# Will this change to a Trainium2 kernel pass its check?

The kernel runs 3 model parts in a row (internvit, dcn, santa) on the 8 cores of one Trainium2 chip. It is written with Tile and Bass and kept as a source tree under src/, which a build step joins into one file. The check builds it, runs it in the instruction-level simulator with the race detector on, and compares the outputs with a reference. The source before the change passes.

## The change

~~~diff
--- a/src/internvit/ln1.py
+++ b/src/internvit/ln1.py
@@ -2,6 +2,7 @@
 from src.internvit import config as cfg
 from src.common.types import ACT, ALU, LOG_EXP, P
 DVE_COPIES = (3, 6)
+EARLY = 4
 def statistics(k, v):
     nc, ins, c = k.nc, k.ins, k.c
     with k.flows.section("vit_statistics") as f:
@@ -12,6 +13,9 @@
         f.finish(e, v.pk0, v.vrow)
         for b, n in enumerate("qkv"):
             f.finish(f.load(f.sp, k.sems.w[b], v.wraw[:, b], ins[cfg.N + "w_" + n].rearrange("(k p) c -> p k c", p=P)), v.wraw)
+        v.loaded = [x_load(k, f, v, b) for b in range(EARLY)]
+        for b in range(EARLY):
+            f.finish(v.loaded[b], v.xs)
         for i in range(2):
             own = f.load(f.sp, k.sems.own[1], v.xo[64 * i : 64 * i + 64, :], ins[cfg.N + "x"][bass.ds(k.spid * cfg.OWN + cfg.HALF * i, cfg.OWN), :])
         f.finish(own, v.xo)
@@ -36,11 +40,13 @@
     p = f.dve.tick(nc.vector.memset(v.ka[64:128, :, :], 0.0))
     f.dve.wait(p)
     f.finish(f.dve.tick(nc.vector.memset(v.ka[64:65, :, :], 1.0)), v.ka)
+def x_load(k, f, v, b):
+    return f.load(f.sp, k.sems.x[b], v.xs[:, b, :], k.ins[cfg.N + "x"][b * P : (b + 1) * P, :])
 def xs_loads(k, f, v):
     f.dve.tick(k.nc.vector.tensor_copy(v.mrs[:], v.mrall[:]))
     there = (f.dve.sem, f.dve.n, f.dve.section)
     f.sp.wait(there)
-    v.loaded = [f.load(f.sp, k.sems.x[b], v.xs[:, b, :], k.ins[cfg.N + "x"][b * P : (b + 1) * P, :]) for b in range(8)]
+    v.loaded += [x_load(k, f, v, b) for b in range(EARLY, 8)]
     f.dve.wait(there)
 class Norm1:
     def __init__(self, k, f, v, banks):
--- a/src/internvit/mlp.py
+++ b/src/internvit/mlp.py
@@ -1,13 +1,14 @@
 from src.internvit import config as cfg
 from src.internvit.feed import Up, down
 from src.internvit.norm2 import Half
+from src.common.pe import warm
 from src.common.types import ALU, GELU, wide
 def first(k, v, m):
     nc, pp = k.nc, k.arena.pp
     with k.flows.section("vit_mlp_a") as f:
         b = Half(k, f, v, m, "B", pp[3][:, 1, 0:128], f.pool)
         o = b.project(pp[3][:, 0, :].rearrange("p (k q) -> p k q", k=8))
-        k.stream.issue(f, "sd2", o)
+        k.stream.issue(f, "sd1", o)
         f.finish(o, v.gotB, k.stream.slot("wo0"), k.stream.slot("wo1"))
         b.residual()
         up = Up(k, f, m, "A")
@@ -42,13 +43,14 @@
         f.pool.wait(up.done[3])
         f.finish(f.pool.tick(k.nc.gpsimd.memset(flag[:], 1.0)), flag)
         d = down(k, f, m, pp[3], up.out, range(8))
+        warm(k, pp[2][:, 0, :], 20)
+        f.end(pp[2], k.c.ones, lanes=("pe",))
         f.finish(d, m.hid, pp[3], *(k.stream.slot(f"down{j}") for j in range(2)))
         f.finish(up.done[3], m.hB, *(k.stream.slot(f"up{j}") for j in range(4)))
         f.finish(up.out[3], k.late.cols, pp[0], pp[1])
 def second_down(k, m):
     with k.flows.section("vit_down_b") as f:
         done = down(k, f, m, k.arena.pp[3], None, range(8, 16))
-        k.stream.issue(f, "sd3", done)
         share(k, f, m, "B", k.arena.pp[3], done, None, 2)
 def share(k, f, m, h, pair, done, carried, first):
     nc = k.nc
--- a/src/santa/down.py
+++ b/src/santa/down.py
@@ -18,20 +18,17 @@
         if core >= 6:
             f.finish(free[n], part)
     return z, (free[14], free[15])
-def reduce(k, s, d):
-    nc, pp = k.nc, k.arena.pp
-    with k.flows.section("santa_reduce") as f:
+def reduce(k, s, d, i):
+    nc, pp, got = k.nc, k.arena.pp, (s.got0, s.got1)[i]
+    with k.flows.section(f"santa_reduce{i}") as f:
         for b, (n, y2) in enumerate(((128, s.y2a), (64, s.y2b))):
-            t, bank = slice(b * P, b * P + n), pp[b]
-            for i, got in enumerate((s.got0, s.got1)):
-                o = bank[:n, i, 0:P]
-                for r in range(8):
-                    nc.tensor.matmul(o, got[:, r, t], k.c.ident[:], start=r == 0, stop=False)
-                ins = nc.tensor.matmul(o, d.y1T[:, i, t], k.c.ident[:], start=False, stop=True)
-            z = f.pe.tick(ins)
+            t, o = slice(b * P, b * P + n), pp[i][:n, b, 0:P]
+            for r in range(8):
+                nc.tensor.matmul(o, got[:, r, t], k.c.ident[:], start=r == 0, stop=False)
+            z = f.pe.tick(nc.tensor.matmul(o, d.y1T[:, i, t], k.c.ident[:], start=False, stop=True))
             f.dve.wait(z)
-            m = f.dve.tick(nc.vector.tensor_add(y2[:n, :].rearrange("p (i c) -> p i c", i=2), bank[:n, :, 0:P], s.bd[:n, :].rearrange("p (i c) -> p i c", i=2)))
-            f.finish(m, y2, bank)
-        f.finish(m, s.bd)
-        f.finish(z, s.got0, s.got1, d.y1T, k.c.ident)
+            m = f.dve.tick(nc.vector.tensor_add(y2[:n, i, :], o, s.bd[:n, i * P : (i + 1) * P]))
+            f.finish(m, y2)
+        f.finish(m, s.bd, pp[i])
+        f.finish(z, got, d.y1T, k.c.ident)
 
--- a/src/santa/mlp.py
+++ b/src/santa/mlp.py
@@ -6,11 +6,12 @@
     with k.flows.section("santa_mlp") as f:
         rows = spread(k, f, s, pp[2])
         warm(k, pp[3][:, 1, :], 16)
-        norm = Norm(k, f, s, rows)
+        norm = Norm(k, f, s, rows, pp[2])
         hid = up(k, f, s, norm, [pp[i // 2][:, i % 2, :].rearrange("p (m q) -> p m q", m=2) for i in range(4)])
-        f.sp.wait(norm.h[3])
+        k.stream.issue(f, "sd3", norm.h[1])
+        f.pe.wait(norm.last)
         z, last = down(k, f, s, hid, [pp[2 + i // 2][:, i % 2, :] for i in range(4)])
-        f.finish(hid[-1], pp[0], pp[1], s.tt, s.mr, s.mv, s.rs, s.yall, s.st3all, k.tail.cols, k.c.eps5, k.c.ones)
+        f.finish(hid[-1], pp[0], pp[1], s.tt, s.mv, s.rs, s.yall, s.st3all, k.tail.cols, k.c.eps5, k.c.ones)
         f.finish(last[0], pp[2], pp[3])
         f.finish(last[1], pp[2], pp[3])
         f.finish(z, s.hid, s.h, k.c.identf, *(k.stream.slot(f"s{n}{j}") for n in "ud" for j in range(4)))
--- a/src/santa/plan.py
+++ b/src/santa/plan.py
@@ -2,8 +2,8 @@
 PLACES = {
     "part0": ([8, 192], BF16, 51200),
     "part1": ([8, 192], BF16, 54272),
-    "y2a": ([256], BF16, 57344),
-    "y2b": ([256], BF16, 57856),
+    "y2a": ([2, 128], BF16, 57344),
+    "y2b": ([2, 128], BF16, 57856),
     "bd": ([256], BF16, 72640),
 }
 OVER_UP = {
@@ -13,7 +13,6 @@
     "st3all": ([8, 3, 6], F32, 12288),
     "tt": ([4, 192], F32, 16384),
     "h": ([16, 192], BF16, 19456),
-    "mr": ([2, 192], F32, 25600),
     "hid": ([8, 192], BF16, 27136),
     "mv": ([3, 2], F32, 30208),
     "rs": ([3], F32, 30240),
@@ -21,5 +20,5 @@
 ROWS_Y0A = {"y0a": ([4, 1024], BF16, 0)}
 ROWS_Y0B = {"every0": ([8, 512], BF16, 0)}
 ROWS_Y1 = {"every1": ([8, 4, 256], BF16, 0)}
-ROWS_Y2 = {"every2": ([8, 256], BF16, 0), "every3": ([8, 256], BF16, 4096)}
+ROWS_Y2 = {f"every2{h}{i}": ([8, 128], BF16, 2048 * (2 * i + "ab".index(h))) for i in range(2) for h in "ab"}
 
--- a/src/santa/up.py
+++ b/src/santa/up.py
@@ -15,19 +15,17 @@
         for b in range(3):
             col = s.mv[:, b, 0:1] if i == 0 else s.rs[:, b : b + 1]
             ins = nc.tensor.matmul(bank[:, i, 64 * b : 64 * b + 64], col.broadcast_to([P, P]), c.identf[:, 1::2], start=b == 0, stop=b == 2, skip_group_check=True)
-    m = f.pe.tick(ins)
-    f.dve.wait(m)
-    return f.dve.tick(nc.vector.tensor_copy(s.mr[:], bank[:, :, 0:192]))
+    return f.pe.tick(ins)
 class Norm:
-    def __init__(self, k, f, s, spread):
-        self.k, self.f, self.s, self.spread, self.h = k, f, s, spread, {}
+    def __init__(self, k, f, s, spread, rows):
+        self.k, self.f, self.s, self.spread, self.rows, self.h = k, f, s, spread, rows, {}
     def block(self, j):
         k, f, s, nc = self.k, self.f, self.s, self.k.nc
         t = s.tt[:, j % 4, :]
         f.dve.wait(self.spread, self.h.get(j - 4))
-        m = f.dve.tick(nc.vector.tensor_tensor(t, s.yall[:, j // 2, j % 2, :], s.mr[:, 0, :], ALU.subtract))
+        m = f.dve.tick(nc.vector.tensor_tensor(t, s.yall[:, j // 2, j % 2, :], self.rows[:, 0, 0:192], ALU.subtract))
         f.dve.wait(m)
-        m = f.dve.tick(nc.vector.tensor_tensor(t, t, s.mr[:, 1, :], ALU.mult))
+        m = self.last = f.dve.tick(nc.vector.tensor_tensor(t, t, self.rows[:, 1, 0:192], ALU.mult))
         f.act.wait(m)
         self.h[j] = f.act.tick(nc.scalar.activation(s.h[:, j, :], t, ACT.Identity, bias=k.tail.col(cfg.N + "b_m", j), scale=k.tail.col(cfg.N + "g_m", j)))
 def up(k, f, s, norm, banks):
--- a/src/schedule.py
+++ b/src/schedule.py
@@ -31,7 +31,7 @@
     k.tail = Pack(k, dcn.COLUMNS + santa.COLUMNS, d.pk2, d.cols2)
     k.pid, k.spid = k.nc.vector.partition_id(), k.nc.sync.partition_id()
     return v, m, d, s
-def store(k, s, i):
+def store(k, s, i, part=0):
     o = k.outs[i]
     rows = lambda out, in_: k.nc.sync.dma_start(out=out, in_=in_, cond=k.spid == 0)
     if i == 0:
@@ -42,10 +42,10 @@
         for b in range(4):
             rows(o.rearrange("(b p) (r c) -> b p r c", p=P, r=8)[b], s.every1[:, :, b, :])
     else:
-        rows(o[0:P, :].rearrange("p (r c) -> p r c", r=8), s.every2[:])
-        rows(o[P:192, :].rearrange("p (r c) -> p r c", r=8), s.every3[0:64])
+        for h, a, n in (("a", 0, P), ("b", P, 64)):
+            rows(o[a : a + n, :].rearrange("p (r m c) -> m p r c", r=8, m=2)[part], getattr(s, f"every2{h}{part}")[0:n])
 def arrivals(v, m, d, s):
-    return [v.mrall, v.gotA, v.gotB, *(getattr(m, n + h) for n in "hg" for h in "AB"), d.yT, d.flags, d.x1allA, d.d2gotA, d.x1allB, d.d2gotB, d.stallA, d.stallB, d.h2allA, d.h2allB, s.st3all, s.yall, s.every0, s.every1, s.got0, s.got1, s.every2, s.every3]
+    return [v.mrall, v.gotA, v.gotB, *(getattr(m, n + h) for n in "hg" for h in "AB"), d.yT, d.flags, d.x1allA, d.d2gotA, d.x1allB, d.d2gotB, d.stallA, d.stallB, d.h2allA, d.h2allB, s.st3all, s.yall, s.every0, s.every1, s.got0, s.got1, *(getattr(s, f"every2{h}{i}") for i in range(2) for h in "ab")]
 def pair(line, out, mine):
     line.landed(line.to_sibling(out, mine), out)
 def run(k):
@@ -73,12 +73,12 @@
             line.landed(line.swap(getattr(d, "d2got" + h)[:], getattr(d, "d2p" + h)[:], "R p s c -> s p R c"), getattr(d, "d2got" + h)[:])
         vmlp.second_down(k, m)
         pair(line, m.gB[:], m.sB[:])
-        vmlp.total(k, m, "B")
         cross1.run(k, d)
         for h in "AB":
             for n, pattern in (("stall", "R p b c -> S p R b c"), ("h2all", "R p c -> S p R c")):
                 t, src = getattr(d, n + h), getattr(d, n[:2] + h)
                 line.landed(line.gather(t[:], src[:], pattern), t[:])
+        vmlp.total(k, m, "B")
         finish.run(k, d, m, s)
         line.landed(line.gather(s.st3all[:], d.st3[:], "R p b c -> S p R b c"), s.st3all[:])
         line.landed(line.gather(s.yall[:], d.y1T[:], "R p m t -> S p R m t"), s.yall[:])
@@ -87,10 +87,12 @@
         smlp.run(k, s)
         store(k, s, 0)
         store(k, s, 1)
-        line.landed(line.swap(s.got0[:], s.part0[:], "R p s t -> s p R t"), s.got0[:])
-        line.landed(line.swap(s.got1[:], s.part1[:], "R p s t -> s p R t"), s.got1[:])
-        reduce(k, s, d)
-        line.to_first(lambda r: s.every2[:, r], s.y2a[:], s.every2)
-        line.to_first(lambda r: s.every3[0:64, r], s.y2b[0:64], s.every3)
-        store(k, s, 2)
+        for i, (got, part) in enumerate(((s.got0, s.part0), (s.got1, s.part1))):
+            line.landed(line.swap(got[:], part[:], "R p s t -> s p R t"), got[:])
+            reduce(k, s, d, i)
+            for h, n, y2 in (("a", P, s.y2a), ("b", 64, s.y2b)):
+                every = getattr(s, f"every2{h}{i}")
+                line.to_first(lambda r: every[0:n, r], y2[0:n, i], every)
+        for i in range(2):
+            store(k, s, 2, i)
 
~~~

## Review

The diff makes the issue in vit_mlp_a stop at "sd1" instead of "sd2", moves the issue of "sd3" from vit_down_b to santa_mlp, and drops an f.sp.wait in src/santa/mlp.py. Which lines of src/ define the stream, its slots and its groups, and at which points is each group issued?

~~~text
$ grep -rnE 'stream|"sd[0-9]|class Stream|def issue|def slot' src
src/internvit/norm2.py:15:        w = [k.stream.view("wo0"), k.stream.view("wo1")]
src/internvit/feed.py:10:        w = [k.stream.view(f"up{g // 2 * 2 + i}") for i in range(2)]
src/internvit/feed.py:26:        w = k.stream.view(f"down{j // 4}")
src/internvit/mlp.py:10:        k.stream.issue(f, "sd2", o)
src/internvit/mlp.py:11:        f.finish(o, v.gotB, k.stream.slot("wo0"), k.stream.slot("wo1"))
src/internvit/mlp.py:26:        f.finish(up.done[3], m.hA, *(k.stream.slot(f"up{j}") for j in range(4)))
src/internvit/mlp.py:45:        f.finish(d, m.hid, pp[3], *(k.stream.slot(f"down{j}") for j in range(2)))
src/internvit/mlp.py:46:        f.finish(up.done[3], m.hB, *(k.stream.slot(f"up{j}") for j in range(4)))
src/internvit/mlp.py:51:        k.stream.issue(f, "sd3", done)
src/internvit/mlp.py:64:    f.finish(done, m.hid, *(k.stream.slot(f"down{j}") for j in range(first, 4)))
src/internvit/half_b.py:38:        f.finish(o, k.stream.slot("wo0"), k.stream.slot("wo1"))
src/internvit/enter.py:11:        k.stream.issue(f, "su0")
src/schedule.py:21:    k.stream.plan(vit.loads(ins) + dcn.loads(ins) + santa.loads(ins), [*range(19), 0, 1, 6])
src/dcn/cross0.py:22:        m = product(k, f, self.z[0], k.stream.view("c0"), self.rhs, 8)
src/dcn/cross0.py:33:        m = product(k, f, self.z[1], k.stream.view("d1"), self.rhs, 8)
src/dcn/cross0.py:40:        w = k.stream.view("d23", 0)
src/dcn/cross0.py:75:        f.finish(b.hidden, d.yT, k.stream.slot("c0"), k.stream.slot("d1"))
src/dcn/cross0.py:76:        f.finish(b.shared, k.stream.slot("d23"), k.c.ident)
src/dcn/finish.py:35:        w3 = k.stream.view("d23", 1)
src/dcn/finish.py:62:        f.finish(z, d.h2allA, d.h2allB, k.stream.slot("d23"))
src/dcn/weights.py:6:        w = k.stream.view(key)
src/dcn/weights.py:7:        k.stream.ready(f.dve, key)
src/dcn/weights.py:9:        f.finish(m, k.stream.slot(key))
src/dcn/cross1.py:11:            z = product(k, f, z1, k.stream.view("c1"), lambda j: x1all[:, j // 2, j % 2, :], 16)
src/dcn/cross1.py:43:        f.finish(z, k.stream.slot("c1"))
src/common/stream.py:1:class Stream:
src/common/stream.py:11:    def slot(self, key):
src/common/stream.py:19:    def issue(self, flow, upto, credit=None):
src/common/kernel.py:5:from src.common.stream import Stream
src/common/kernel.py:13:        self.stream = Stream(self.tc, self.arena)
src/santa/down.py:4:    w = [k.stream.view(f"sd{j}") for j in range(4)]
src/santa/mlp.py:16:        f.finish(z, s.hid, s.h, k.c.identf, *(k.stream.slot(f"s{n}{j}") for n in "ud" for j in range(4)))
src/santa/up.py:35:    w = [k.stream.view(f"su{j}") for j in range(4)]
~~~

The grep showed class Stream at src/common/stream.py line 1 with issue at line 19, and the issues: "su0" in enter.py line 11, "sd2" in mlp.py line 10, "sd3" in mlp.py line 51. How does issue choose the loads for "upto", which semaphore and ring place does each load take, and what does the credit argument guard?

~~~text
$ cat -n src/common/stream.py | sed -n '1,60p'
1	class Stream:
2	    def __init__(self, tc, arena):
3	        self.arena = arena
4	        self.sems = [tc.alloc_semaphore(f"slot_{i}") for i in range(len(arena.ring))]
5	        self.keys, self.loads, self.slots, self.marks = [], {}, {}, {}
6	        self.next = 0
7	    def plan(self, loads, slots):
8	        for (key, parts), slot in zip(loads, slots, strict=True):
9	            self.keys.append(key)
10	            self.loads[key], self.slots[key] = parts, slot
11	    def slot(self, key):
12	        return self.arena.ring[self.slots[key]]
13	    def view(self, key, part=0):
14	        at = 0
15	        for i, (_, (a, b)) in enumerate(self.loads[key]):
16	            if i == part:
17	                return self.slot(key)[:, at : at + a * b].rearrange("p (a b) -> p a b", a=a)
18	            at += a * b
19	    def issue(self, flow, upto, credit=None):
20	        flow.sp.wait(credit)
21	        last = self.keys.index(upto)
22	        while self.next <= last:
23	            key = self.keys[self.next]
24	            for part, (src, _) in enumerate(self.loads[key]):
25	                self.marks[key] = flow.load(flow.sp, self.sems[self.slots[key]], self.view(key, part), src)
26	            flow.finish(self.marks[key], self.slot(key))
27	            self.next += 1
28	    def ready(self, lane, key):
29	        lane.wait(self.marks[key])
~~~

issue loops from self.next up to the key, one semaphore per slot, and schedule.py line 21 ends the slot list with 0, 1, 6. Which keys of santa.loads fall there is not printed. From src/santa/down.py line 4, which takes views sd0 to sd3: which wait does its matmul loop make on each load, and what do the returned ticks stand for?

~~~text
$ cat -n src/santa/down.py | sed -n '1,38p'
1	from src.common.types import P
2	def down(k, f, s, hid, banks):
3	    nc, free, marks = k.nc, {}, {}
4	    w = [k.stream.view(f"sd{j}") for j in range(4)]
5	    for n in range(16):
6	        i, core = n // 8, n % 8
7	        m, bank = 2 * core + i, banks[n % 4][:, 0:192]
8	        f.pe.wait(free.get(n - 4))
9	        for j in range(8):
10	            f.pe.wait(hid[j])
11	            ins = nc.tensor.matmul(bank, w[j // 2][:, j % 2, m * P : (m + 1) * P], s.hid[:, j, :], start=j == 0, stop=j == 7)
12	        z = f.pe.tick(ins)
13	        part = (s.part0, s.part1)[i]
14	        lane = (f.dve, f.act)[n % 2]
15	        lane.wait(z)
16	        copy = nc.vector.tensor_copy if n % 2 == 0 else nc.scalar.copy
17	        free[n] = lane.tick(copy(part[:, core, :], bank))
18	        if core >= 6:
19	            f.finish(free[n], part)
20	    return z, (free[14], free[15])
21	def reduce(k, s, d):
22	    nc, pp = k.nc, k.arena.pp
23	    with k.flows.section("santa_reduce") as f:
24	        for b, (n, y2) in enumerate(((128, s.y2a), (64, s.y2b))):
25	            t, bank = slice(b * P, b * P + n), pp[b]
26	            for i, got in enumerate((s.got0, s.got1)):
27	                o = bank[:n, i, 0:P]
28	                for r in range(8):
29	                    nc.tensor.matmul(o, got[:, r, t], k.c.ident[:], start=r == 0, stop=False)
30	                ins = nc.tensor.matmul(o, d.y1T[:, i, t], k.c.ident[:], start=False, stop=True)
31	            z = f.pe.tick(ins)
32	            f.dve.wait(z)
33	            m = f.dve.tick(nc.vector.tensor_add(y2[:n, :].rearrange("p (i c) -> p i c", i=2), bank[:n, :, 0:P], s.bd[:n, :].rearrange("p (i c) -> p i c", i=2)))
34	            f.finish(m, y2, bank)
35	        f.finish(m, s.bd)
36	        f.finish(z, s.got0, s.got1, d.y1T, k.c.ident)
~~~

The loads and marks of an issue go through the flow helpers. From f.finish, f.end, f.load, section, landed, to_first and the warm call in the diff: in which files and at which lines of src/ are those defined, and where is the loads function of each part?

~~~text
$ grep -rnE 'def (finish|end|load|loads|section|landed|to_first|warm|swap|gather|wait|tick|spread|down|share|total)\b|class ' src
src/internvit/config.py:13:def loads(ins):
src/internvit/norm2.py:4:class Half:
src/internvit/norm2.py:40:    def finish(self):
src/internvit/feed.py:3:class Up:
src/internvit/feed.py:22:def down(k, f, m, pair, hid, blocks=range(16)):
src/internvit/mlp.py:53:def share(k, f, m, h, pair, done, carried, first):
src/internvit/mlp.py:65:def total(k, m, h):
src/internvit/attend.py:6:class Attend:
src/internvit/qkv.py:3:class Project:
src/internvit/qkv.py:36:    def spread(self, i, half, bank, m):
src/internvit/ln1.py:45:class Norm1:
src/dcn/config.py:5:def loads(ins):
src/dcn/cross0.py:12:class HalfCross:
src/dcn/cross0.py:38:    def share(self):
src/common/params.py:2:class Pack:
src/common/params.py:9:    def load(self, f, lane, sem):
src/common/arena.py:13:class Arena:
src/common/flow.py:4:class Lane:
src/common/flow.py:7:    def tick(self, ins):
src/common/flow.py:11:    def wait(self, *marks):
src/common/flow.py:16:class Flow:
src/common/flow.py:21:    def load(self, lane, sem, out, in_):
src/common/flow.py:25:    def finish(self, mark, *tensors):
src/common/flow.py:27:    def end(self, *tensors, lanes=ENGINES):
src/common/flow.py:31:class Flows:
src/common/flow.py:38:    def section(self, name):
src/common/stream.py:1:class Stream:
src/common/exchange.py:5:class Line:
src/common/exchange.py:11:    def gather(self, out, mine, pattern):
src/common/exchange.py:17:    def swap(self, out, mine, pattern):
src/common/exchange.py:26:    def to_first(self, slot, mine, every):
src/common/exchange.py:38:    def landed(self, arrival, *tiles):
src/common/exchange.py:40:class Exchange:
src/common/pe.py:2:def warm(k, bank, n):
src/common/kernel.py:6:class Kernel:
src/santa/down.py:2:def down(k, f, s, hid, banks):
src/santa/config.py:5:def loads(ins):
src/santa/up.py:3:def spread(k, f, s, bank):
src/santa/up.py:21:class Norm:
src/build.py:43:class Module:
(42 lines in all)
~~~

down lines 5 to 12 wait on free and hid[j] and on no stream mark; the grep placed Flow, Lane and Flows in src/common/flow.py. The diff puts the sd3 issue in santa_mlp, the section of that loop. What do finish, end and section do to order a load before a reader of the same section, and one of a later section?

~~~text
$ cat -n src/common/flow.py | sed -n '1,60p'
1	from contextlib import contextmanager
2	ENGINES = ("pe", "act", "dve", "pool", "sp")
3	SETS = 3
4	class Lane:
5	    def __init__(self, eng, sem, section):
6	        self.eng, self.sem, self.section, self.n, self.seen = eng, sem, section, 0, {}
7	    def tick(self, ins):
8	        ins.then_inc(self.sem, 1)
9	        self.n += 1
10	        return (self.sem, self.n, self.section)
11	    def wait(self, *marks):
12	        for mark in marks:
13	            if mark is not None and mark[2] == self.section and self.seen.get(id(mark[0]), 0) < mark[1]:
14	                self.seen[id(mark[0])] = mark[1]
15	                self.eng.wait_ge(mark[0], mark[1])
16	class Flow:
17	    def __init__(self, done, lanes, section):
18	        self.done, self.lanes, self.section, self.loads = done, lanes, section, {}
19	        for name, lane in lanes.items():
20	            setattr(self, name, lane)
21	    def load(self, lane, sem, out, in_):
22	        lane.eng.dma_start(out=out, in_=in_).then_inc(sem, 16)
23	        self.loads[sem] = self.loads.get(sem, 0) + 16
24	        return (sem, self.loads[sem], self.section)
25	    def finish(self, mark, *tensors):
26	        self.done.setdefault(mark[:2], []).extend(t[:] for t in tensors)
27	    def end(self, *tensors, lanes=ENGINES):
28	        for name in lanes:
29	            if self.lanes[name].n:
30	                self.finish((self.lanes[name].sem, self.lanes[name].n), *tensors)
31	class Flows:
32	    def __init__(self, tc):
33	        nc = tc.nc
34	        self.tc, self.count = tc, 0
35	        self.engines = dict(pe=nc.tensor, act=nc.scalar, dve=nc.vector, pool=nc.gpsimd, sp=nc.sync)
36	        self.sems = [{e: tc.alloc_semaphore(f"{e}{i}") for e in ENGINES} for i in range(SETS)]
37	    @contextmanager
38	    def section(self, name):
39	        sems = self.sems[self.count % SETS]
40	        self.count += 1
41	        done = {}
42	        flow = Flow(done, {e: Lane(self.engines[e], sems[e], self.count) for e in ENGINES}, self.count)
43	        with self.tc.tile_critical(name=name, done=done):
44	            yield flow
45	            for lane in flow.lanes.values():
46	                if lane.n:
47	                    done.setdefault((lane.sem, lane.n), [])
48	            for sem, n in flow.loads.items():
49	                done.setdefault((sem, n), [])
~~~

flow.py lines 25 and 26 record a mark in done and make no wait; lines 12 to 15 show waits come from Lane.wait. What happens at a section's border, in tile_critical, was not shown. From the issue on norm.h[1] beside up() in the diff: which waits does up in src/santa/up.py put on PE before down, and does one of them meet a slot semaphore?

~~~text
$ cat -n src/santa/up.py | sed -n '1,60p'
1	from src.santa import config as cfg
2	from src.common.types import ACT, ALU, GELU, P
3	def spread(k, f, s, bank):
4	    nc, c = k.nc, k.c
5	    for b in range(3):
6	        ins = nc.vector.bn_aggr(s.mv[:, b, :], s.st3all[:, :, b, :])
7	    m = f.dve.tick(ins)
8	    f.act.wait(m)
9	    r = f.act.tick(nc.scalar.activation(s.rs[:], s.mv[:, :, 1], ACT.Ln, bias=c.eps5[:]))
10	    f.act.wait(r)
11	    r = f.act.tick(nc.scalar.activation(s.rs[:], s.rs[:], ACT.Exp, scale=-0.5))
12	    nc.scalar.preload_act_table_set(GELU)
13	    f.pe.wait(m, r)
14	    for i in range(2):
15	        for b in range(3):
16	            col = s.mv[:, b, 0:1] if i == 0 else s.rs[:, b : b + 1]
17	            ins = nc.tensor.matmul(bank[:, i, 64 * b : 64 * b + 64], col.broadcast_to([P, P]), c.identf[:, 1::2], start=b == 0, stop=b == 2, skip_group_check=True)
18	    m = f.pe.tick(ins)
19	    f.dve.wait(m)
20	    return f.dve.tick(nc.vector.tensor_copy(s.mr[:], bank[:, :, 0:192]))
21	class Norm:
22	    def __init__(self, k, f, s, spread):
23	        self.k, self.f, self.s, self.spread, self.h = k, f, s, spread, {}
24	    def block(self, j):
25	        k, f, s, nc = self.k, self.f, self.s, self.k.nc
26	        t = s.tt[:, j % 4, :]
27	        f.dve.wait(self.spread, self.h.get(j - 4))
28	        m = f.dve.tick(nc.vector.tensor_tensor(t, s.yall[:, j // 2, j % 2, :], s.mr[:, 0, :], ALU.subtract))
29	        f.dve.wait(m)
30	        m = f.dve.tick(nc.vector.tensor_tensor(t, t, s.mr[:, 1, :], ALU.mult))
31	        f.act.wait(m)
32	        self.h[j] = f.act.tick(nc.scalar.activation(s.h[:, j, :], t, ACT.Identity, bias=k.tail.col(cfg.N + "b_m", j), scale=k.tail.col(cfg.N + "g_m", j)))
33	def up(k, f, s, norm, banks):
34	    nc = k.nc
35	    w = [k.stream.view(f"su{j}") for j in range(4)]
36	    def mul(m, j):
37	        return nc.tensor.matmul(banks[m // 2][:, m % 2, 0:192], w[j // 4][:, j % 4, m * P : (m + 1) * P], s.h[:, j, :], start=j == 0 and m % 2 == 0, stop=j == 15, skip_group_check=True)
38	    for j in range(12):
39	        norm.block(j)
40	        f.pe.wait(norm.h[j])
41	        for m in range(8):
42	            mul(m, j)
43	    for j in range(12, 16):
44	        norm.block(j)
45	    out = []
46	    for bank in range(4):
47	        for m in (2 * bank, 2 * bank + 1):
48	            for j in range(12, 16):
49	                f.pe.wait(norm.h[j])
50	                ins = mul(m, j)
51	        f.act.wait(f.pe.tick(ins))
52	        for m in (2 * bank, 2 * bank + 1):
53	            out.append(f.act.tick(nc.scalar.activation(s.hid[:, m, :], banks[bank][:, m % 2, 0:192], ACT.Gelu_apprx_tanh, bias=k.tail.col(cfg.N + "b_up", m))))
54	    return out
~~~

The plan order decides whether sd2 and sd3 are still unissued in santa_mlp. The grep placed loads in three config files under src/. Which keys in which order do they return, and where do ring slots and the region constants lie?

~~~text
$ grep -rnE '"(su|sd|c0|c1|d1|d23|wo|up|down)|f"(su|sd|s\{|wo|up|down|c)|ring|return \[|RING|OVER_UP|ROWS_Y|PLACES' src
src/main.py:14:    for n in ("c0", "c1", "d1", "d2", "d3"):
src/internvit/config.py:15:    out = [(f"wo{j}", [(rows("w_o")[:, 4 * j : 4 * j + 4, :], (4, D))]) for j in range(2)]
src/internvit/config.py:16:    out += [(f"up{j}", [(rows("w_up")[:, 4 * (j % 2) : 4 * (j % 2) + 4, D * (j // 2) : D * (j // 2) + D], (4, D))]) for j in range(4)]
src/internvit/config.py:17:    out += [(f"down{j}", [(rows("w_down")[:, 4 * j : 4 * j + 4, :], (4, D))]) for j in range(4)]
src/internvit/norm2.py:15:        w = [k.stream.view("wo0"), k.stream.view("wo1")]
src/internvit/feed.py:10:        w = [k.stream.view(f"up{g // 2 * 2 + i}") for i in range(2)]
src/internvit/feed.py:26:        w = k.stream.view(f"down{j // 4}")
src/internvit/mlp.py:10:        k.stream.issue(f, "sd2", o)
src/internvit/mlp.py:11:        f.finish(o, v.gotB, k.stream.slot("wo0"), k.stream.slot("wo1"))
src/internvit/mlp.py:26:        f.finish(up.done[3], m.hA, *(k.stream.slot(f"up{j}") for j in range(4)))
src/internvit/mlp.py:45:        f.finish(d, m.hid, pp[3], *(k.stream.slot(f"down{j}") for j in range(2)))
src/internvit/mlp.py:46:        f.finish(up.done[3], m.hB, *(k.stream.slot(f"up{j}") for j in range(4)))
src/internvit/mlp.py:51:        k.stream.issue(f, "sd3", done)
src/internvit/mlp.py:64:    f.finish(done, m.hid, *(k.stream.slot(f"down{j}") for j in range(first, 4)))
src/internvit/half_b.py:38:        f.finish(o, k.stream.slot("wo0"), k.stream.slot("wo1"))
src/internvit/enter.py:11:        k.stream.issue(f, "su0")
src/internvit/attend.py:4:RING = 4
src/internvit/attend.py:46:        f.act.wait(m, self.read.get(n - RING))
src/internvit/attend.py:47:        self.exps[n] = f.act.tick(nc.scalar.activation(v.pT[:, n % RING, :], bank, ACT.Exp))
src/internvit/attend.py:54:        self.read[n] = f.pe.tick(nc.tensor.matmul(self.mixbanks[s % 2], v.va[:, h, kb, :], v.pT[:, n % RING, :], start=kb == 0, stop=kb == 7))
src/schedule.py:23:    v, m, d, s = place("vit", vplan.ENTER), place("mlp", vplan.MLP), place("dcn", dplan.PLACES), place("santa", splan.PLACES)
src/schedule.py:24:    more = [(d, place("dcn2", dplan.LATER)), (d, over("dcn3", dplan.OVER_UP, 2, 4)), (d, over("dcn4", dplan.OVER_C0, 10))]
src/schedule.py:25:    more += [(s, over("santa2", splan.OVER_UP, 2, 4)), (s, over("rows0", splan.ROWS_Y0A, 11)), (s, over("rows1", splan.ROWS_Y0B, 7))]
src/schedule.py:26:    more += [(s, over("rows2", splan.ROWS_Y1, 8, 2)), (s, over("rows3", splan.ROWS_Y2, 10))]
src/schedule.py:48:    return [v.mrall, v.gotA, v.gotB, *(getattr(m, n + h) for n in "hg" for h in "AB"), d.yT, d.flags, d.x1allA, d.d2gotA, d.x1allB, d.d2gotB, d.stallA, d.stallB, d.h2allA, d.h2allB, s.st3all, s.yall, s.every0, s.every1, s.got0, s.got1, s.every2, s.every3]
src/dcn/config.py:7:    out = [(n, [(rows("w_" + n), (16, 256))]) for n in ("c0", "d1", "c1")]
src/dcn/config.py:8:    return out + [("d23", [(rows("w_d2"), (2, 1024)), (rows("w_d3"), (8, 256))])]
src/dcn/cross0.py:22:        m = product(k, f, self.z[0], k.stream.view("c0"), self.rhs, 8)
src/dcn/cross0.py:33:        m = product(k, f, self.z[1], k.stream.view("d1"), self.rhs, 8)
src/dcn/cross0.py:40:        w = k.stream.view("d23", 0)
src/dcn/cross0.py:75:        f.finish(b.hidden, d.yT, k.stream.slot("c0"), k.stream.slot("d1"))
src/dcn/cross0.py:76:        f.finish(b.shared, k.stream.slot("d23"), k.c.ident)
src/dcn/plan.py:2:PLACES = {
src/dcn/plan.py:32:OVER_UP = {
src/dcn/finish.py:35:        w3 = k.stream.view("d23", 1)
src/dcn/finish.py:62:        f.finish(z, d.h2allA, d.h2allB, k.stream.slot("d23"))
src/dcn/weights.py:5:    for key in ("c0", "d1"):
src/dcn/cross1.py:11:            z = product(k, f, z1, k.stream.view("c1"), lambda j: x1all[:, j // 2, j % 2, :], 16)
src/dcn/cross1.py:43:        f.finish(z, k.stream.slot("c1"))
src/common/arena.py:7:RING_AT = 0
(61 lines in all)
~~~

The diff also splits the final to_first calls and moves total "B" behind the gathers, and the grep placed Line at src/common/exchange.py line 5. How do landed, swap, gather and to_first use semaphores?

~~~text
$ cat -n src/common/exchange.py | sed -n '1,60p'
1	from contextlib import contextmanager
2	from concourse import mybir
3	from concourse.replica_groups import get_cc_xor_peer_info, get_hbm_peer
4	from src.common.types import CORES, GROUPS
5	class Line:
6	    def __init__(self, tc, cc):
7	        self.tc, self.cc, self.used = tc, cc, 0
8	    def _sem(self):
9	        self.used += 1
10	        return self.cc.sems[self.used - 1]
11	    def gather(self, out, mine, pattern):
12	        sem = self._sem()
13	        return sem, self.cc.remote_dma_broadcast_einops(out, mine, remote_sem=sem, repeat=pattern)
14	    def meet(self, flags, flag):
15	        sem, inc = self.gather(flags[:], flag[:], "R p c -> S p R c")
16	        self.cc.wait_inc(sem, inc, acquire=[flags[:]], block_collective=True)
17	    def swap(self, out, mine, pattern):
18	        sem = self._sem()
19	        return sem, self.cc.remote_dma_broadcast_einops(out, mine, remote_sem=sem, rearrange=pattern)
20	    def to_sibling(self, out, mine):
21	        sem = self._sem()
22	        for arm in self.tc.SwitchCoreId([mybir.EngineType.Pool], n=128):
23	            peer = get_hbm_peer(arm.pa)
24	            self.cc.remote_dma(out, mine, remote_sem=sem, pid=peer.peer_pid, routing_id=peer.peer_routing_id, dma_engine_mask=peer.peer_dma_mask)
25	        return sem, 16
26	    def to_first(self, slot, mine, every):
27	        sem = self._sem()
28	        route = lambda core, rank, node: get_cc_xor_peer_info(core, rank, node_id_4=node)
29	        total = sum(bin(route(r, r, 0).peer_dma_mask).count("1") for r in range(1, CORES))
30	        self.tc.nc.sync.dma_start(out=slot(0), in_=mine)
31	        for arm in self.tc.SwitchCoreId([mybir.EngineType.Pool], n=128):
32	            rank = arm.logical % CORES
33	            if rank:
34	                to = route(arm.logical, rank, arm.node_id_4)
35	                self.cc.remote_dma(slot(rank), mine, remote_sem=sem, pid=to.peer_pid, routing_id=to.peer_routing_id, dma_engine_mask=to.peer_dma_mask)
36	            else:
37	                self.cc.wait_inc(sem, total, acquire=[every[:]])
38	    def landed(self, arrival, *tiles):
39	        self.cc.wait_inc(arrival[0], arrival[1], acquire=list(tiles))
40	class Exchange:
41	    def __init__(self, k):
42	        self.k = k
43	    @contextmanager
44	    def line(self, n, outs):
45	        with self.k.tc.collective(replica_groups=GROUPS, sems=n, shared_outs=outs) as cc:
46	            yield Line(self.k.tc, cc)
~~~

PE in up waits on norm.h[j] alone (lines 40, 49), not on a slot semaphore; the one configuration grep does not show the santa key lines. Line takes a fresh semaphore per transfer, and the diff adds to_first calls. From src/schedule.py lines 24 to 26 and 48: where is the semaphore number set, which order do the calls keep, and what lies over slot 10?

~~~text
$ cat -n src/schedule.py | sed -n '14,93p'
14	from src.santa import mlp as smlp
15	from src.santa import plan as splan
16	from src.santa.down import reduce
17	def setup(k):
18	    sem, ins = k.tc.alloc_semaphore, k.ins
19	    k.sems = SimpleNamespace(x=[sem(f"x{i}") for i in range(8)], own=[sem(f"own{i}") for i in range(2)], w=[sem(f"w{i}") for i in range(3)], early=sem("early"), late=sem("late"), tail=sem("tail"))
20	    consts.make(k)
21	    k.stream.plan(vit.loads(ins) + dcn.loads(ins) + santa.loads(ins), [*range(19), 0, 1, 6])
22	    place, over = k.arena.place, k.arena.over_slots
23	    v, m, d, s = place("vit", vplan.ENTER), place("mlp", vplan.MLP), place("dcn", dplan.PLACES), place("santa", splan.PLACES)
24	    more = [(d, place("dcn2", dplan.LATER)), (d, over("dcn3", dplan.OVER_UP, 2, 4)), (d, over("dcn4", dplan.OVER_C0, 10))]
25	    more += [(s, over("santa2", splan.OVER_UP, 2, 4)), (s, over("rows0", splan.ROWS_Y0A, 11)), (s, over("rows1", splan.ROWS_Y0B, 7))]
26	    more += [(s, over("rows2", splan.ROWS_Y1, 8, 2)), (s, over("rows3", splan.ROWS_Y2, 10))]
27	    for layer, tensors in more:
28	        vars(layer).update(vars(tensors))
29	    k.early = Pack(k, vit.EARLY, v.pk0, v.cols0, v.cols0b)
30	    k.late = Pack(k, vit.LATE, v.pk1, v.cols1, v.cols1b)
31	    k.tail = Pack(k, dcn.COLUMNS + santa.COLUMNS, d.pk2, d.cols2)
32	    k.pid, k.spid = k.nc.vector.partition_id(), k.nc.sync.partition_id()
33	    return v, m, d, s
34	def store(k, s, i):
35	    o = k.outs[i]
36	    rows = lambda out, in_: k.nc.sync.dma_start(out=out, in_=in_, cond=k.spid == 0)
37	    if i == 0:
38	        rows(o[0:512, :].rearrange("(b p) c -> p b c", p=P), s.y0a[:])
39	        for h in range(2):
40	            rows(o[512:1024, 512 * h : 512 * h + 512].rearrange("(r q) c -> q r c", r=8), s.every0[64 * h : 64 * h + 64])
41	    elif i == 1:
42	        for b in range(4):
43	            rows(o.rearrange("(b p) (r c) -> b p r c", p=P, r=8)[b], s.every1[:, :, b, :])
44	    else:
45	        rows(o[0:P, :].rearrange("p (r c) -> p r c", r=8), s.every2[:])
46	        rows(o[P:192, :].rearrange("p (r c) -> p r c", r=8), s.every3[0:64])
47	def arrivals(v, m, d, s):
48	    return [v.mrall, v.gotA, v.gotB, *(getattr(m, n + h) for n in "hg" for h in "AB"), d.yT, d.flags, d.x1allA, d.d2gotA, d.x1allB, d.d2gotB, d.stallA, d.stallB, d.h2allA, d.h2allB, s.st3all, s.yall, s.every0, s.every1, s.got0, s.got1, s.every2, s.every3]
49	def pair(line, out, mine):
50	    line.landed(line.to_sibling(out, mine), out)
51	def run(k):
52	    v, m, d, s = setup(k)
53	    pp, tiles = k.arena.pp, arrivals(v, m, d, s)
54	    att = Attend(k, v, (pp[0], pp[3]), [pp[2][:, i, :] for i in range(2)], [pp[1][:, i, :] for i in range(2)])
55	    with k.x.line(len(tiles), [t[tuple(slice(None) for _ in t.shape)] for t in tiles]) as line:
56	        ln1.statistics(k, v)
57	        line.landed(line.gather(v.mrall[:], v.mr[:], "R p c -> S p R c"), v.mrall[:])
58	        enter.run(k, v, att)
59	        line.landed(enter.to_owners(line, v.mixa, v.gotA), v.gotA[:])
60	        half_b.run(k, v, m, att)
61	        line.landed(enter.to_owners(line, v.mixb, v.gotB), v.gotB[:])
62	        pair(line, m.hA[:, 1], m.hA[:, 0])
63	        vmlp.first(k, v, m)
64	        pair(line, m.hB[:, 1], m.hB[:, 0])
65	        pair(line, m.gA[:], m.sA[:])
66	        vmlp.total(k, m, "A")
67	        line.landed(line.gather(d.yT[:], m.y0A[:], "R p k j -> S p R k j"), d.yT[:])
68	        vmlp.second_up(k, m, lambda f: weights.load_rows(k, f, d, (s.bd, santa.N + "b_down")), lambda f: weights.fold(k, f), d.flag)
69	        line.meet(d.flags, d.flag)
70	        cross0.run(k, d)
71	        for h in "AB":
72	            line.landed(line.gather(getattr(d, "x1all" + h)[:], getattr(d, "x1h" + h)[:], "R p m c -> S p R m c"), getattr(d, "x1all" + h)[:])
73	            line.landed(line.swap(getattr(d, "d2got" + h)[:], getattr(d, "d2p" + h)[:], "R p s c -> s p R c"), getattr(d, "d2got" + h)[:])
74	        vmlp.second_down(k, m)
75	        pair(line, m.gB[:], m.sB[:])
76	        vmlp.total(k, m, "B")
77	        cross1.run(k, d)
78	        for h in "AB":
79	            for n, pattern in (("stall", "R p b c -> S p R b c"), ("h2all", "R p c -> S p R c")):
80	                t, src = getattr(d, n + h), getattr(d, n[:2] + h)
81	                line.landed(line.gather(t[:], src[:], pattern), t[:])
82	        finish.run(k, d, m, s)
83	        line.landed(line.gather(s.st3all[:], d.st3[:], "R p b c -> S p R b c"), s.st3all[:])
84	        line.landed(line.gather(s.yall[:], d.y1T[:], "R p m t -> S p R m t"), s.yall[:])
85	        line.to_first(lambda r: s.every0[:, r], m.y0r[:], s.every0)
86	        line.to_first(lambda r: s.every1[:, r], d.y1[:], s.every1)
87	        smlp.run(k, s)
88	        store(k, s, 0)
89	        store(k, s, 1)
90	        line.landed(line.swap(s.got0[:], s.part0[:], "R p s t -> s p R t"), s.got0[:])
91	        line.landed(line.swap(s.got1[:], s.part1[:], "R p s t -> s p R t"), s.got1[:])
92	        reduce(k, s, d)
93	        line.to_first(lambda r: s.every2[:, r], s.y2a[:], s.every2)
~~~

The plan order for santa decides which keys take slots 0, 1 and 6, and the grep for definitions placed its loads function at src/santa/config.py line 5, without printing its keys. In which order does it list su0 to su3 and sd0 to sd3?

~~~text
$ cat -n src/santa/config.py | sed -n '1,30p'
1	N = "santa_"
2	EPS = 1e-5
3	T = 192
4	COLUMNS = [N + n for n in ("g_m", "b_m", "b_up")]
5	def loads(ins):
6	    rows = lambda n: ins[N + n].rearrange("(k p) c -> p k c", p=128)
7	    out = [(f"su{j}", [(rows("w_up")[:, 4 * j : 4 * j + 4, :], (4, 1024))]) for j in range(4)]
8	    return out + [(f"sd{j}", [(rows("w_down")[:, 2 * j : 2 * j + 2, :], (2, 2048))]) for j in range(4)]
~~~

Inside one section, a Lane.wait on a load's mark would order the load before PE reads it; whether tile_critical adds such a wait was not shown. flow.py line 43 enters tile_critical with done; which lines of lib/concourse define it and say how the done marks are used?

~~~text
$ grep -rnE tile_critical lib/concourse
(library or docs, not printed)
~~~

src/santa/config.py lines 7 and 8 with line 21 put sd1, sd2, sd3 in slots 0, 1, 6, and schedule.py line 55 scales semaphores with tiles. The grep pointed to lib/concourse/tile_rust.pyi line 849, the tile_critical definition. Does it order instructions inside the body, or wait on done marks for later readers alone?

~~~text
$ cat -n lib/concourse/tile_rust.pyi | sed -n '849,926p'
(library or docs, not printed)
~~~

Of tile_critical, the lines from tile_rust.pyi 849 show just the signature with the done argument; they do not show whether tile_critical orders instructions inside its body. flow.py lines 12 to 15 and 25 to 26 show that a wait comes from Lane.wait and that finish makes none. Does the changed kernel report a race between the sd2 or sd3 load and the matmuls of down?

## Verdict

1. The change issues sd2 and sd3 inside santa_mlp, after norm.h[1]. Before, sd2 was issued in vit_mlp_a and sd3 in vit_down_b.
2. santa/config.py lines 7 to 8 and schedule.py line 21 give sd1, sd2, sd3 the slots 0, 1, 6. stream.py line 25 loads them with the semaphores of those slots; line 26 calls finish.
3. flow.py lines 25 to 26: finish records the mark in done and makes no wait. Before, the loads belonged to earlier sections, so a section border likely ordered them before the readers.
4. Now the reader is in the same section. down lines 8 to 12 wait on free and hid[j], then read w[j // 2], from j = 4 on sd2 and sd3. up lines 40 and 49 wait on norm.h. The added f.pe.wait(norm.last) meets a DVE tick. The grep for stream showed ready called at src/dcn/weights.py line 7, for c0 and d1 (line 5), not here. The DMA writes into slots 1 and 6 and the PE reads are unordered: this fires.
5. Row statistics in pp[2]: norm.last orders the last DVE read before down writes that bank. Closed.
6. Semaphore number: schedule.py line 55 uses len(tiles), which grows with the new tiles. Closed.
7. Open, weighed as lesser: the memory of v.xs for the early loads, the moved total "B", the border of tile_critical, and slot 10 under every2.

Forecast: data race.

## The check

~~~text
tile_stack_internvit_dcn_santa.py: 34 modules, 1389 lines
E   concourse.bass_interp.WorkerRaceCondition: Worker process crashed during simulation: 1 (exit code 1), 2 (exit code 1), 3 (exit code 1), 4 (exit code 1), 5 (exit code 1), 6 (exit code 1), 7 (exit code 1), 8 (exit code 1)
E   Worker 1 raised bass_rust.RaceCondition: Single-core race (core 0)
E   READ(timed_kernel/ring1_95) without proper synchronization with prior op WRITE(timed_kernel/ring1_95) that updates slot_1 to 32, but this READ only waited on slot_1 >= 16. The prior op is SDMA packets on HWDGE queue of SP (qSPDynamicHW) engines 0,1,2,3,4,5,6,7,8,9,10,11,12,13,14,15 (#48 on engine 0).
E   Prior Instruction I-3441 :  SP DMACopy wait:S[collective_2_88]>=16 out=[dt.bfloat16@timed_kernel/ring1_95_set:[[4096, 128], [2048, 2], [1, 2048]]] in=[dt.bfloat16@santa_w_down_set+1048576:[[2048, 128], [262144, 2], [1, 2048]]] queue=qSPDynamicHW mode=Copy oob_is_err=True cce_op=AluOpType.bypass single_packet=False ant_dge_precooked=True  update:S[slot_1]+=16 layer=timed_kernel
E   Current Instruction I-3453 :  PE Matmult wait:S[act0]>=47 out=[dt.float32@pp2_set:[[1024, 128], [1, 192]]] in=[dt.bfloat16@timed_kernel/santa2_hid_239_set+768:[[1536, 128], [1, 192]], dt.bfloat16@timed_kernel/ring1_95_set:[[4096, 128], [1, 128]]] start_tensor_calc=False stop_tensor_calc=False tile_size=(128, 128) tile_position=(0, 0)  layer=timed_kernel
E   Prior WRITE AP: PhysicalAccessPattern(ap=[[4096, 128], [2048, 2], [1, 2048]], offset=0, dtype=dt.bfloat16, dynamic_ap_info=None, memref='timed_kernel/ring1_95', memsetref='timed_kernel/ring1_95_set', shape_register=None, bass_ap=None)
E   Current READ AP: PhysicalAccessPattern(ap=[[4096, 128], [1, 128]], offset=0, dtype=dt.bfloat16, dynamic_ap_info=None, memref='timed_kernel/ring1_95', memsetref='timed_kernel/ring1_95_set', shape_register=None, bass_ap=None)
E   Shadow view of prior WRITE:1596
E   Shadow view of current READ:532
E   Prior Instruction Traceback:
E     File "test_sim_stack_internvit_dcn_santa.py", line 1161, in test_tile_stack_internvit_dcn_santa
E       _rtest()
E     File "test_sim_stack_internvit_dcn_santa.py", line 867, in test_tile_stack_internvit_dcn_santa
E       _ret = tile_stack_internvit_dcn_santa_kernel(tc, ins, outs)
E     File "src/main.py:23, in tile_stack_internvit_dcn_santa_kernel
E       schedule__run(k)
E     File "src/schedule.py:87, in schedule__run
E       santa_mlp__run(k, s)
E     File "src/santa/mlp.py:11, in santa_mlp__run
E       k.stream.issue(f, "sd3", norm.h[1])
E     File "src/common/stream.py:25, in issue
E       self.marks[key] = flow.load(flow.sp, self.sems[self.slots[key]], self.view(key, part), src)
E     File "src/common/flow.py:22, in load
E       lane.eng.dma_start(out=out, in_=in_).then_inc(sem, 16)
E   Current Instruction Traceback:
E     File "test_sim_stack_internvit_dcn_santa.py", line 1161, in test_tile_stack_internvit_dcn_santa
E       _rtest()
E     File "test_sim_stack_internvit_dcn_santa.py", line 867, in test_tile_stack_internvit_dcn_santa
E       _ret = tile_stack_internvit_dcn_santa_kernel(tc, ins, outs)
E     File "src/main.py:23, in tile_stack_internvit_dcn_santa_kernel
E       schedule__run(k)
E     File "src/schedule.py:87, in schedule__run
E       santa_mlp__run(k, s)
E     File "src/santa/mlp.py:13, in santa_mlp__run
E       z, last = santa_down__down(k, f, s, hid, [pp[2 + i // 2][:, i % 2, :] for i in range(4)])
E     File "src/santa/down.py:11, in santa_down__down
E       ins = nc.tensor.matmul(bank, w[j // 2][:, j % 2, m * common_types__P : (m + 1) * common_types__P], s.hid[:, j, :], start=j == 0, stop=j == 7)
E   caused by RuntimeError: in instruction I-3453: OpDebugInfo(OpDebugInfoData { op_name: None, tensorizer_id: None, filename: Some("tile_stack_internvit_dcn_santa.py"), lineno: Some(343), bass_funcname: Some("santa_down__down"), kernel_name: Some("test_tile_stack_internvit_dcn_santa:timed_kernel"), 
E   (The other workers' errors are in this exception's `raised`, and on stderr.)
1 failed
~~~

## Finding the cause

The run showed a RaceCondition: sd2's load at stream.py line 25 brings slot_1 to 32, while the Matmult at down.py line 11 had waited for slot_1 >= 16. Is a wait inside a section counted from the section's start or from the kernel's?

~~~text
$ grep -rnE 'done=|tile_critical.*(sem|count|clear)|(clear|reset|zero|rebase).*(critical|section)|(critical|section).*(clear|reset|zero|rebase)' docs
(library or docs, not printed)
~~~

The traceback names src/santa/mlp.py lines 11 and 13 as the issue and the call of down in the same section. Which order do norm, up, the issue and down have in that file, and which waits stand between them on PE?

~~~text
$ cat -n src/santa/mlp.py | sed -n '1,30p'
1	from src.santa.down import down
2	from src.santa.up import Norm, spread, up
3	from src.common.pe import warm
4	def run(k, s):
5	    nc, pp = k.nc, k.arena.pp
6	    with k.flows.section("santa_mlp") as f:
7	        rows = spread(k, f, s, pp[2])
8	        warm(k, pp[3][:, 1, :], 16)
9	        norm = Norm(k, f, s, rows, pp[2])
10	        hid = up(k, f, s, norm, [pp[i // 2][:, i % 2, :].rearrange("p (m q) -> p m q", m=2) for i in range(4)])
11	        k.stream.issue(f, "sd3", norm.h[1])
12	        f.pe.wait(norm.last)
13	        z, last = down(k, f, s, hid, [pp[2 + i // 2][:, i % 2, :] for i in range(4)])
14	        f.finish(hid[-1], pp[0], pp[1], s.tt, s.mv, s.rs, s.yall, s.st3all, k.tail.cols, k.c.eps5, k.c.ones)
15	        f.finish(last[0], pp[2], pp[3])
16	        f.finish(last[1], pp[2], pp[3])
17	        f.finish(z, s.hid, s.h, k.c.identf, *(k.stream.slot(f"s{n}{j}") for n in "ud" for j in range(4)))
~~~

The grep pointed to docs/trainium-docs/programming-models/02-tile.md lines 118 and 147: between two instructions of one body Tile sets no wait, and a value listed in done= is relative to the start of its section. mlp.py lines 6 to 13 keep issue and down in one section, with PE waiting for norm.last alone between them. Does the check pass once PE waits for each load's mark before its first matmul?

The message names the sd2 load, an SP DMA into ring1_95 that brings slot_1 to 32, and the Matmult of down, which had waited for slot_1 >= 16 only. The change moved the issue up to sd3 to src/santa/mlp.py line 11, so sd2 and sd3 are loaded in santa_mlp, the section in which line 13 runs down. stream.py line 26 only records the mark for the section's end; between two instructions of one body Tile sets no wait. down.py lines 8 and 10 make PE wait for free and hid[j], and mlp.py line 12 for norm.last; none of these marks is a slot mark. At j = 4 PE therefore reads sd2 while its DMA is unordered; sd3 at j = 6 has the same gap.

~~~diff
--- a/src/santa/down.py
+++ b/src/santa/down.py
@@ -8,6 +8,7 @@
         f.pe.wait(free.get(n - 4))
         for j in range(8):
             f.pe.wait(hid[j])
+            k.stream.ready(f.pe, f"sd{j // 2}")
             ins = nc.tensor.matmul(bank, w[j // 2][:, j % 2, m * P : (m + 1) * P], s.hid[:, j, :], start=j == 0, stop=j == 7)
         z = f.pe.tick(ins)
         part = (s.part0, s.part1)[i]
~~~

The check likely passes. PE waits for the marks of sd2 and sd3 before the first matmul that reads each; Lane.wait skips the marks of sd0 and sd1, which belong to an earlier section. A second fault of the change, for example in the early x loads, remains possible.

~~~text
tile_stack_internvit_dcn_santa.py: 34 modules, 1390 lines
Relative error of output 0 in the simulator: 2.823e-03
Relative error of output 1 in the simulator: 4.592e-03
Relative error of output 2 in the simulator: 5.191e-03
1 passed
~~~

## Why

The change moved the issue of sd2 and sd3 to src/santa/mlp.py line 11, inside the section santa_mlp that also runs down. In src/common/stream.py, line 25 starts each load and line 26 records its mark through finish, which makes no wait. PE waited for norm.last, then in down for free and hid[j], none of them a slot mark, so none held the matmul at src/santa/down.py line 11 for the sd2 DMA. The RaceCondition names ring1_95, with slot_1 reaching 32 and the read having waited for 16. Adding k.stream.ready on PE made the check pass; the runs do not isolate sd3.

Here down without slot waits held while sd2 and sd3 were issued in earlier sections, raced on sd2 once both were issued in its own section, and held there with PE waiting for their marks.

Read before the verdict: src/common/stream.py:1-60, src/santa/down.py:1-38, src/common/flow.py:1-60, src/santa/up.py:1-60, src/common/exchange.py:1-60, src/schedule.py:14-93, src/santa/config.py:1-30, lib/concourse/tile_rust.pyi:849-926.
